# Will this change to a Trainium2 kernel pass its check?

The kernel runs 3 model parts in a row (pe, gru, lumina) on the 8 cores of one Trainium2 chip. It is written with Tile and Bass and kept as a source tree under src/, which a build step joins into one file. The check builds it, runs it in the instruction-level simulator with the race detector on, and compares the outputs with a reference. The source before the change passes.

## The change

~~~diff
--- a/src/lumina/bound.py
+++ b/src/lumina/bound.py
@@ -3,7 +3,7 @@
 ALU = mybir.AluOpType
 AX = mybir.AxisListType
 PER_SQUARE = c.SCALE * c.HEAD / 2 * (1 + 1 / 64)
-LIMIT = 0.001
+LIMIT = 21.5 / PER_SQUARE
 def squares(nc, t, s, stream, tk):
     v = nc.vector
     for ticket in tk["lg"]:
--- a/src/pe/attention.py
+++ b/src/pe/attention.py
@@ -8,7 +8,7 @@
 Q, PER = 256, 5
 PAIRS, THREE = (6, 0, 4), 10
 AB = ("A", "B")
-FLOOR, UNSAFE = 2.0**-60, 1e30
+FLOOR, UNSAFE = 2.0**-60, 2.0**-58
 def head(h):
     return slice(64 * h, 64 * h + 64)
 def pair_of(n):
@@ -61,36 +61,39 @@
     step = (at - c.FIRST) // 128
     out = t["send"][head(h), :, 0 : c.G].rearrange("p r (t i) -> p t r i", t=6)[:, step : step + 2, :, :]
     return out, lambda x: x.rearrange("p (t r i) -> p t r i", t=2, r=8)
-def divide(nc, a, t, s, b):
-    v, bank = nc.vector, 2 + b % 2
+def divide(nc, a, t, k, s, b):
+    v, bank, last = nc.vector, 2 + b % 2, b + 1 == len(BLOCKS)
     s.po.wait(v, PER * b + PER)
     cl, rc = t["cl"][:, b % 2, :], t["rc"][:, b % 2, :]
     for h in range(2):
         s.cl.up(v.tensor_scalar(cl[head(h)], a.bank(bank, Q, rows=head(1 - h), at=Q * h), FLOOR, None, ALU.max))
     s.cl.wait(v, 2 * b + 2)
-    if b + 1 < len(BLOCKS):
-        s.rc.up(v.reciprocal(rc, cl))
-        s.rc.wait(v, b + 1)
-    else:
+    s.fm.up(v.tensor_reduce(out=t["fm"][:, b : b + 1], in_=cl, axis=AX.X, op=ALU.min))
+    if last:
         s.cl.wait(nc.scalar, 2 * b + 2)
         s.rc.wait(nc.scalar, b - 1)
         s.nd.wait(nc.scalar, 2 * b - 2)
         s.ln.wait(nc.scalar, s.ln.up(attend.log_sums(nc, cl, rc)))
-        s.ln.wait(v, s.ln.up(attend.inverse(nc, rc)))
+        s.ln.up(attend.inverse(nc, rc))
+        cross_minimum(nc, a, t, k, s)
+        s.ln.wait(v, 2)
+    else:
+        s.rc.up(v.reciprocal(rc, cl))
+        s.rc.wait(v, b + 1)
     for h in range(2):
         out, cut = slots(t, b, h)
         s.nd.up(attend.weigh(nc, out, cut(a.bank(bank, Q, rows=head(h), at=Q * h)), cut(rc[head(h)])))
-    s.fm.up(v.tensor_reduce(out=t["fm"][:, b : b + 1], in_=cl, axis=AX.X, op=ALU.min))
-def report(nc, a, t, k, s):
+def cross_minimum(nc, a, t, k, s):
     v = nc.vector
     s.fm.wait(v, 5)
     s.fm.up(v.tensor_reduce(out=t["fm"][:, 5:6], in_=t["fm"][:, 0:5], axis=AX.X, op=ALU.min))
     s.fm.wait(nc.tensor, 6)
     s.ex.wait(nc.tensor, PER * len(BLOCKS))
-    row = a.bank(0, 128, rows=slice(0, 1))
-    s.fl.up(nc.tensor.matmul(row, lhsT=t["fm"][:, 5:6], rhs=k.ident32[:, :], start=True, stop=True))
+    s.fl.up(nc.tensor.matmul(a.bank(0, 128, rows=slice(0, 1)), lhsT=t["fm"][:, 5:6], rhs=k.ident32[:, :], start=True, stop=True))
+def report(nc, a, t, s):
+    v = nc.vector
     s.fl.wait(v, 1)
-    s.fm.up(v.tensor_reduce(out=t["fm"][0:1, 6:7], in_=row, axis=AX.X, op=ALU.min))
+    s.fm.up(v.tensor_reduce(out=t["fm"][0:1, 6:7], in_=a.bank(0, 128, rows=slice(0, 1)), axis=AX.X, op=ALU.min))
     s.fm.wait(v, 7)
     s.fg.up(v.tensor_scalar(t["flag"][:, :], t["fm"][0:1, 6:7], UNSAFE, None, ALU.is_le))
 def programs(nc, a, t, k, s, late):
@@ -104,6 +107,6 @@
         weigh(nc, a, t, s, n)
         late(n)
         if n % PER == PER - 1:
-            divide(nc, a, t, s, n // PER)
-    report(nc, a, t, k, s)
+            divide(nc, a, t, k, s, n // PER)
+    report(nc, a, t, s)
 
~~~

## Review

The diff changes LIMIT in bound.py, UNSAFE, the order inside divide and the flag reduction in src/pe/attention.py. This look reads the first 60 lines of that file, before the rest: which banks, tiles and semaphores do divide and report use, and what stands around them on each engine?

~~~text
$ cat -n src/pe/attention.py | sed -n '1,60p'
1	from concourse import mybir
2	from src.common import attend
3	from src.pe import config as c
4	AF = mybir.ActivationFunctionType
5	ALU = mybir.AluOpType
6	AX = mybir.AxisListType
7	BLOCKS = (512, 0, 256, 768, 1024)
8	Q, PER = 256, 5
9	PAIRS, THREE = (6, 0, 4), 10
10	AB = ("A", "B")
11	FLOOR, UNSAFE = 2.0**-60, 1e30
12	def head(h):
13	    return slice(64 * h, 64 * h + 64)
14	def pair_of(n):
15	    if n < THREE:
16	        return (0, 4)[n % 2], n - 2
17	    return PAIRS[(n - THREE) % 3], n - 3 if n > THREE else -1
18	def scores(nc, a, t, s, n):
19	    b, (pair, before) = n // PER, pair_of(n)
20	    s.ex.wait(nc.tensor, before + 1)
21	    if n == 0:
22	        s.ro.wait(nc.tensor, 10)
23	        s.nq.wait(nc.tensor, 2)
24	        s.fr.wait(nc.tensor, 3)
25	        s.ht.wait(nc.tensor, 10)
26	    if n == 1:
27	        s.t1.wait(nc.tensor, 5)
28	    if n == THREE:
29	        s.ro.wait(nc.tensor, 12)
30	        s.nq.wait(nc.tensor, 3)
31	        s.vv.wait(nc.tensor, 5)
32	    q = slice(BLOCKS[b], BLOCKS[b] + Q)
33	    for kt in range(2):
34	        j = 2 * (n % PER) + kt
35	        for h, x in enumerate(AB):
36	            last = nc.tensor.matmul(a.bank(pair + h, Q, at=Q * kt), lhsT=t["K" + x][:, 128 * j : 128 * j + 128], rhs=t["Q" + x][:, q], start=True, stop=True)
37	    s.st2.up(last)
38	def exponentials(nc, a, t, s, n):
39	    s.kb.wait(nc.scalar, 5)
40	    s.st2.wait(nc.scalar, n + 1)
41	    s.po.wait(nc.scalar, n - 2)
42	    s.ex.up(nc.scalar.activation(t["PT"][:, n % 3, :], a.bank(pair_of(n)[0], 1024), AF.Exp, bias=t["ksm"][:, 7:8], scale=c.SCALE))
43	def weigh(nc, a, t, s, n):
44	    b = n // PER
45	    s.ex.wait(nc.tensor, n + 1)
46	    if n % PER == 0:
47	        s.nd.wait(nc.tensor, 2 * b - 2)
48	        s.nk.wait(nc.tensor, 3)
49	        s.nq.wait(nc.tensor, 3 if b else 0)
50	    s.vv.wait(nc.tensor, 5 if n == PER - 1 else 4)
51	    for kt in range(2):
52	        j = 2 * (n % PER) + kt
53	        for h in range(2):
54	            last = nc.tensor.matmul(a.bank(2 + b % 2, Q, at=Q * h), lhsT=t["V"][:, j, 64 * h : 64 * h + 128], rhs=t["PT"][:, n % 3, 512 * h + Q * kt : 512 * h + Q * kt + Q],
55	                                    start=j == 0 and h == 0, stop=j == c.TILES - 1, skip_group_check=True)
56	    s.po.up(last)
57	def slots(t, b, h):
58	    at = BLOCKS[b]
59	    if at < c.FIRST:
60	        return t["send"][head(h), at // 64 : at // 64 + 4, c.G :], lambda x: x.rearrange("p (r i) -> p r i", r=4)
~~~

Lines 1 to 60 show pairs of banks rotating over 6, 0 and 4 from step 10, values accumulating in bank 2 + b % 2, and UNSAFE at 1e30 before the change. This look follows divide and report from the diff: what order did they have, and what does programs issue after scores?

~~~text
$ cat -n src/pe/attention.py | sed -n '61,112p'
61	    step = (at - c.FIRST) // 128
62	    out = t["send"][head(h), :, 0 : c.G].rearrange("p r (t i) -> p t r i", t=6)[:, step : step + 2, :, :]
63	    return out, lambda x: x.rearrange("p (t r i) -> p t r i", t=2, r=8)
64	def divide(nc, a, t, s, b):
65	    v, bank = nc.vector, 2 + b % 2
66	    s.po.wait(v, PER * b + PER)
67	    cl, rc = t["cl"][:, b % 2, :], t["rc"][:, b % 2, :]
68	    for h in range(2):
69	        s.cl.up(v.tensor_scalar(cl[head(h)], a.bank(bank, Q, rows=head(1 - h), at=Q * h), FLOOR, None, ALU.max))
70	    s.cl.wait(v, 2 * b + 2)
71	    if b + 1 < len(BLOCKS):
72	        s.rc.up(v.reciprocal(rc, cl))
73	        s.rc.wait(v, b + 1)
74	    else:
75	        s.cl.wait(nc.scalar, 2 * b + 2)
76	        s.rc.wait(nc.scalar, b - 1)
77	        s.nd.wait(nc.scalar, 2 * b - 2)
78	        s.ln.wait(nc.scalar, s.ln.up(attend.log_sums(nc, cl, rc)))
79	        s.ln.wait(v, s.ln.up(attend.inverse(nc, rc)))
80	    for h in range(2):
81	        out, cut = slots(t, b, h)
82	        s.nd.up(attend.weigh(nc, out, cut(a.bank(bank, Q, rows=head(h), at=Q * h)), cut(rc[head(h)])))
83	    s.fm.up(v.tensor_reduce(out=t["fm"][:, b : b + 1], in_=cl, axis=AX.X, op=ALU.min))
84	def report(nc, a, t, k, s):
85	    v = nc.vector
86	    s.fm.wait(v, 5)
87	    s.fm.up(v.tensor_reduce(out=t["fm"][:, 5:6], in_=t["fm"][:, 0:5], axis=AX.X, op=ALU.min))
88	    s.fm.wait(nc.tensor, 6)
89	    s.ex.wait(nc.tensor, PER * len(BLOCKS))
90	    row = a.bank(0, 128, rows=slice(0, 1))
91	    s.fl.up(nc.tensor.matmul(row, lhsT=t["fm"][:, 5:6], rhs=k.ident32[:, :], start=True, stop=True))
92	    s.fl.wait(v, 1)
93	    s.fm.up(v.tensor_reduce(out=t["fm"][0:1, 6:7], in_=row, axis=AX.X, op=ALU.min))
94	    s.fm.wait(v, 7)
95	    s.fg.up(v.tensor_scalar(t["flag"][:, :], t["fm"][0:1, 6:7], UNSAFE, None, ALU.is_le))
96	def programs(nc, a, t, k, s, late):
97	    steps = PER * len(BLOCKS)
98	    for n in range(2):
99	        scores(nc, a, t, s, n)
100	    for n in range(steps):
101	        if n + 2 < steps:
102	            scores(nc, a, t, s, n + 2)
103	        exponentials(nc, a, t, s, n)
104	        weigh(nc, a, t, s, n)
105	        late(n)
106	        if n % PER == PER - 1:
107	            divide(nc, a, t, s, n // PER)
108	    report(nc, a, t, k, s)
~~~

Old lines 73 to 95 show the minimum taken after weigh and the row matmul placed in bank 0 after 25 exponentials; the new order moves both earlier. This look follows the flag and the semaphores fl, fm, fg, ln: where in the whole of src are they raised, awaited, or read?

~~~text
$ grep -rnE 's\.(fl|fm|fg|ln)\b|flag|"fm"|"(fl|fg|ln)"|LIMIT|PER_SQUARE|UNSAFE|cross_minimum|true_max' src
src/pe/front.py:100:        close(nc, a, s, done, "dve act pe pool", [(s.fg, ["flag", "send"])])
src/pe/attention_true_max.py:8:    with tc.If(tc.nc.values_load(t["flag"][0:1, 0:1], min_val=0, max_val=1) != 0, preferred_fallthrough_block=False):
src/pe/plan.py:26:    "fm": ("D", 3808, (128, 8), F32),
src/pe/plan.py:27:    "flag": ("D", 3840, (1, 1), I32),
src/pe/ln_m.py:32:    s.fm.up(norm.fold_mix(nc, a.bank(3, 2), k.mix2, mv(t, "e")))
src/pe/ln_m.py:34:    s.fm.wait(nc.vector, 1)
src/pe/attention.py:11:FLOOR, UNSAFE = 2.0**-60, 1e30
src/pe/attention.py:78:        s.ln.wait(nc.scalar, s.ln.up(attend.log_sums(nc, cl, rc)))
src/pe/attention.py:79:        s.ln.wait(v, s.ln.up(attend.inverse(nc, rc)))
src/pe/attention.py:83:    s.fm.up(v.tensor_reduce(out=t["fm"][:, b : b + 1], in_=cl, axis=AX.X, op=ALU.min))
src/pe/attention.py:86:    s.fm.wait(v, 5)
src/pe/attention.py:87:    s.fm.up(v.tensor_reduce(out=t["fm"][:, 5:6], in_=t["fm"][:, 0:5], axis=AX.X, op=ALU.min))
src/pe/attention.py:88:    s.fm.wait(nc.tensor, 6)
src/pe/attention.py:91:    s.fl.up(nc.tensor.matmul(row, lhsT=t["fm"][:, 5:6], rhs=k.ident32[:, :], start=True, stop=True))
src/pe/attention.py:92:    s.fl.wait(v, 1)
src/pe/attention.py:93:    s.fm.up(v.tensor_reduce(out=t["fm"][0:1, 6:7], in_=row, axis=AX.X, op=ALU.min))
src/pe/attention.py:94:    s.fm.wait(v, 7)
src/pe/attention.py:95:    s.fg.up(v.tensor_scalar(t["flag"][:, :], t["fm"][0:1, 6:7], UNSAFE, None, ALU.is_le))
src/schedule.py:10:from src.lumina import attention_true_max as l_true_max
src/schedule.py:15:from src.pe import attention_true_max, back, front, load, mlp_section
src/schedule.py:36:        attention_true_max.again(tc, a, t, k)
src/schedule.py:50:    flag = l_true_max.load_flag(nc, t)
src/schedule.py:53:        l_true_max.again(tc, a, t, k, flag)
src/lumina/bound.py:5:PER_SQUARE = c.SCALE * c.HEAD / 2 * (1 + 1 / 64)
src/lumina/bound.py:6:LIMIT = 0.001
src/lumina/bound.py:23:    s.lb.wait(v, s.lb.up(v.tensor_scalar(sb[:, 3:4], sb[:, 2:3], LIMIT, None, ALU.is_le)))
src/lumina/bound.py:25:    s.lb.up(v.scalar_tensor_tensor(sb[:, 1:2], sb[:, 2:3], -PER_SQUARE, sb[:, 3:4], ALU.mult, ALU.mult))
src/lumina/bound.py:26:    s.lf2.up(v.tensor_scalar(t["lflag"][:, :], sb[0:1, 2:3], LIMIT, None, ALU.is_gt))
src/lumina/attention_true_max.py:6:def load_flag(nc, t):
src/lumina/attention_true_max.py:7:    return nc.values_load(t["lflag"][0:1, 0:1], min_val=0, max_val=1)
src/lumina/attention_true_max.py:8:def again(tc, a, t, k, flag):
src/lumina/attention_true_max.py:9:    with tc.If(flag != 0, preferred_fallthrough_block=False):
src/lumina/plan.py:26:    "lflag": ("D", 2976, (1, 1), I32),
src/lumina/ln.py:14:    s.fm.up(norm.fold_mix(nc, a.bank(bank, 2), k.mix4, t["lmv"][:, 0:2]))
src/lumina/ln.py:16:    s.fm.wait(nc.vector, s.fm.count())
src/lumina/attention.py:32:            s.ln.up(attend.log_sums(nc, a.bank(bank, 256, rows=sums, at=at), t["lrc"][p, slot, :]))
src/lumina/attention.py:33:        s.ln.wait(nc.scalar, s.ln.count())
~~~

The grep shows fg closing flag and send at src/pe/front.py line 100, flag read at src/pe/attention_true_max.py line 8, and LIMIT used in src/lumina/bound.py. This look follows flag into its reader: what does the branch repeat once flag is 1, and which tiles does it read?

~~~text
$ cat -n src/pe/attention_true_max.py | sed -n '1,60p'
1	from concourse import mybir
2	from src.common import attend
3	from src.pe import config as c
4	from src.pe.attention import AB, BLOCKS, PAIRS, PER, Q, head, slots
5	AF = mybir.ActivationFunctionType
6	CHUNKS = ((0, 512), (512, 512), (1024, 256))
7	def again(tc, a, t, k):
8	    with tc.If(tc.nc.values_load(t["flag"][0:1, 0:1], min_val=0, max_val=1) != 0, preferred_fallthrough_block=False):
9	        for b in range(len(BLOCKS)):
10	            maxima(tc.nc, a, t, k, b)
11	            block(tc.nc, a, t, b)
12	def maxima(nc, a, t, k, b):
13	    for i in range(2):
14	        at = BLOCKS[b] + 128 * i
15	        for h, x in enumerate(AB):
16	            for j, (key, w) in enumerate(CHUNKS):
17	                ps = a.bank(h, w)
18	                nc.tensor.matmul(ps, lhsT=t["Q" + x][head(h), at : at + 128], rhs=t["K" + x][head(h), key : key + w], start=True, stop=True)
19	                attend.maxima(nc, ps, t["fmx"][:, h, j : j + 1])
20	        attend.negate(nc, t["fmx"][:, :, :], t["nmx"][:, i, :])
21	        for h, x in enumerate(AB):
22	            row = slice(64 - 64 * h, 65 - 64 * h)
23	            ps = a.bank_bf(4 + h, 128, rows=row)
24	            nc.tensor.transpose(ps, t["nmx"][:, i, h : h + 1], k.ident)
25	            nc.vector.tensor_copy(t["Q" + x][row, at : at + 128], ps)
26	def block(nc, a, t, b):
27	    q, bank = slice(BLOCKS[b], BLOCKS[b] + Q), 2 + b % 2
28	    for n in range(PER):
29	        pair = PAIRS[n % 3]
30	        for kt in range(2):
31	            j = 2 * n + kt
32	            for h, x in enumerate(AB):
33	                nc.tensor.matmul(a.bank(pair + h, Q, at=Q * kt), lhsT=t["K" + x][:, 128 * j : 128 * j + 128], rhs=t["Q" + x][:, q], start=True, stop=True)
34	        p = t["PT"][:, n % 3, :]
35	        nc.scalar.activation(p, a.bank(pair, 1024), AF.Exp, scale=c.SCALE)
36	        for kt in range(2):
37	            j = 2 * n + kt
38	            for h in range(2):
39	                nc.tensor.matmul(a.bank(bank, Q, at=Q * h), lhsT=t["V"][:, j, 64 * h : 64 * h + 128], rhs=p[:, 512 * h + Q * kt : 512 * h + Q * kt + Q],
40	                                 start=j == 0 and h == 0, stop=j == c.TILES - 1, skip_group_check=True)
41	    for h in range(2):
42	        rc = t["rc"][head(h), 0, :]
43	        nc.vector.reciprocal(rc, a.bank(bank, Q, rows=head(1 - h), at=Q * h))
44	        out, cut = slots(t, b, h)
45	        attend.weigh(nc, out, cut(a.bank(bank, Q, rows=head(h), at=Q * h)), cut(rc))
~~~

The same grep shows LIMIT at src/lumina/bound.py lines 6, 23 and 26; lflag is set at line 26. This look reads that file: what is compared with LIMIT, and what bias or scale does the ordinary path take when the value is at or below 21.5 / PER_SQUARE?

~~~text
$ cat -n src/lumina/bound.py | sed -n '1,40p'
1	from concourse import mybir
2	from src.lumina import config as c
3	ALU = mybir.AluOpType
4	AX = mybir.AxisListType
5	PER_SQUARE = c.SCALE * c.HEAD / 2 * (1 + 1 / 64)
6	LIMIT = 0.001
7	def squares(nc, t, s, stream, tk):
8	    v = nc.vector
9	    for ticket in tk["lg"]:
10	        stream.need(v, ticket)
11	    g = t["lgp"]
12	    s.lq.wait(v, s.lq.up(v.tensor_tensor(out=g[:, :], in0=g[:, :], in1=g[:, :], op=ALU.mult)))
13	    with nc.allow_low_precision("a bound, with a margin of 1/64"):
14	        s.lq.wait(v, s.lq.up(v.tensor_reduce(out=t["lgs"][:, 0:2], in_=g[:, :].rearrange("p (h d) -> p h d", h=2), axis=AX.X, op=ALU.max)))
15	        s.ls.up(v.tensor_tensor(out=t["lgs"][:, 2:3], in0=t["lgs"][:, 0:1], in1=t["lgs"][:, 1:2], op=ALU.add))
16	def spread(nc, a, t, s):
17	    s.ls.wait(nc.tensor, 1)
18	    s.lp.up(nc.tensor.matmul(a.bank(0, 1, at=120), lhsT=t["ones"][0:1, :], rhs=t["lgs"][:, 2:3], start=True, stop=True))
19	def store(nc, a, t, s):
20	    v, sb = nc.vector, t["lsb"]
21	    s.lp.wait(v, 1)
22	    s.lb.wait(v, s.lb.up(v.tensor_copy(sb[:, 2:3], a.bank(0, 1, at=120))))
23	    s.lb.wait(v, s.lb.up(v.tensor_scalar(sb[:, 3:4], sb[:, 2:3], LIMIT, None, ALU.is_le)))
24	    s.lb.up(v.tensor_scalar(sb[:, 0:1], sb[:, 3:4], c.SCALE, None, ALU.mult))
25	    s.lb.up(v.scalar_tensor_tensor(sb[:, 1:2], sb[:, 2:3], -PER_SQUARE, sb[:, 3:4], ALU.mult, ALU.mult))
26	    s.lf2.up(v.tensor_scalar(t["lflag"][:, :], sb[0:1, 2:3], LIMIT, None, ALU.is_gt))
~~~

src/pe/attention_true_max.py repeats all five blocks into send through slots, and src/lumina/bound.py sets a bias of minus PER_SQUARE times the squares only up to LIMIT. This look follows attend.weigh, attend.log_sums and attend.inverse, and the bias ksm column 7: on which engines do they run, and what sets the bias and Q rows?

~~~text
$ grep -rnE 'def (weigh|log_sums|inverse|maxima|negate|up|wait|count)\b|return nc\.|"ksm"|s\.(kb|nq|nk|qb|nd)\b|class .*[Ss]em' src
src/pe/mlp.py:10:def up(nc, a, t, s, stream, tk, m):
src/pe/attention_true_max.py:12:def maxima(nc, a, t, k, b):
src/pe/plan.py:25:    "ksm": ("D", 3776, (128, 8), F32),
src/pe/attention.py:23:        s.nq.wait(nc.tensor, 2)
src/pe/attention.py:30:        s.nq.wait(nc.tensor, 3)
src/pe/attention.py:39:    s.kb.wait(nc.scalar, 5)
src/pe/attention.py:42:    s.ex.up(nc.scalar.activation(t["PT"][:, n % 3, :], a.bank(pair_of(n)[0], 1024), AF.Exp, bias=t["ksm"][:, 7:8], scale=c.SCALE))
src/pe/attention.py:43:def weigh(nc, a, t, s, n):
src/pe/attention.py:47:        s.nd.wait(nc.tensor, 2 * b - 2)
src/pe/attention.py:48:        s.nk.wait(nc.tensor, 3)
src/pe/attention.py:49:        s.nq.wait(nc.tensor, 3 if b else 0)
src/pe/attention.py:77:        s.nd.wait(nc.scalar, 2 * b - 2)
src/pe/attention.py:82:        s.nd.up(attend.weigh(nc, out, cut(a.bank(bank, Q, rows=head(h), at=Q * h)), cut(rc[head(h)])))
src/pe/qkv.py:42:    s.nk.wait(nc.tensor, (m - 2) // 2 + 1 if m > 1 and m % 2 == 0 else 0)
src/pe/qkv.py:43:    s.nq.wait(nc.tensor, (m - 2) // 2 + 1 if m > 1 and m % 2 else 0)
src/pe/qkv.py:52:    s.qb.up(nc.scalar.activation(t["qk0"][:, col, at : at + n], a.bank(2 + m % 2, n), AF.Identity, bias=t["beff"][:, col : col + 1]))
src/pe/qkv.py:55:    s.qb.wait(nc.tensor, m + 1)
src/pe/qkv.py:75:    s.qb.wait(nc.vector, m + 1)
src/pe/qkv.py:93:        s.nk.up(nc.vector.tensor_reduce(out=t["ksm"][:, m // 2 : m // 2 + 1], in_=a.bank(2 + m % 2, n), axis=mybir.AxisListType.X, op=ALU.max))
src/pe/qkv.py:100:        s.nq.up(last)
src/pe/qkv.py:102:    v, x = nc.vector, t["ksm"]
src/pe/qkv.py:103:    s.nk.wait(v, 3)
src/pe/qkv.py:104:    s.kb.up(v.tensor_reduce(out=x[:, 4:5], in_=x[:, 0:3], axis=mybir.AxisListType.X, op=ALU.max))
src/pe/qkv.py:105:    s.kb.wait(v, 1)
src/pe/qkv.py:107:        s.kb.up(v.tensor_copy(x[64 * h : 64 * h + 64, 5:6], x[64 - 64 * h : 128 - 64 * h, 4:5]))
src/pe/qkv.py:108:    s.kb.wait(v, 3)
src/pe/qkv.py:109:    s.kb.up(v.tensor_tensor(out=x[:, 6:7], in0=x[:, 4:5], in1=x[:, 5:6], op=ALU.max))
src/pe/qkv.py:110:    s.kb.wait(v, 4)
src/pe/qkv.py:111:    s.kb.up(v.tensor_scalar(x[:, 7:8], x[:, 6:7], -c.SCALE * c.HEAD / 2 * MARGIN, None, ALU.mult))
src/pe/out.py:4:    return nc.dram_tensor("y0_g", [c.ROWS - c.FIRST, c.D], BF), nc.dram_tensor("y0_e", [c.FIRST, c.D], BF)
src/gru/out.py:42:    return nc.dram_tensor("y1_all", [c.STEPS * 128, c.D], BF)
src/common/norm.py:4:    return nc.vector.scalar_tensor_tensor(mv[:, 1:2], mv[:, 0:1], mv[:, 0:1], mv[:, 1:2], ALU.mult, ALU.add)
src/common/norm.py:6:    return nc.tensor.matmul(ps, lhsT=mix, rhs=mv, start=True, stop=True)
src/common/norm.py:8:    return nc.vector.scalar_tensor_tensor(mv[:, 1:2], mv[:, 0:1], mv[:, 0:1], mv[:, 1:2], ALU.mult, ALU.subtract)
src/common/norm.py:15:    return nc.gpsimd.tensor_tensor(out=out, in0=out, in1=mhalf, op=ALU.pow)
src/common/norm.py:17:    return nc.vector.tensor_scalar(out, x, mean, r, ALU.subtract, ALU.mult)
src/common/rope.py:12:    return nc.scalar.copy(dst, csrow[:, j, :, :].unsqueeze(3).broadcast_to([128, n, 32, 2]))
src/common/rope.py:14:    return nc.tensor.matmul(ps[:, n :: w] if w > 1 else ps, lhsT=dup[:, j, tile, :], rhs=ident, start=True, stop=True, skip_group_check=True)
src/common/sems.py:2:class Sem:
src/common/sems.py:10:    def count(self):
(55 lines in all)
~~~

The bias is set on the vector engine at src/pe/qkv.py lines 102 to 111; those lines did not show the engines of attend, and the grep names class Sem. The literal wait of 2 on ln, and fm with 5 and 6, rest on how src/common/sems.py counts: what do up, wait and count do there?

~~~text
$ cat -n src/common/sems.py | sed -n '1,60p'
1	ENGINES = {"pe": "tensor", "act": "scalar", "dve": "vector", "pool": "gpsimd"}
2	class Sem:
3	    def __init__(self, tc, name):
4	        self.sem = tc.alloc_semaphore(name)
5	        self.n = self.base = 0
6	        self.seen = {}
7	    def rebase(self):
8	        self.base = self.n
9	        return self
10	    def count(self):
11	        return self.n - self.base
12	    def up(self, inst, by=1):
13	        inst.then_inc(self.sem, by)
14	        self.n += by
15	        return self.count()
16	    def wait(self, engine, value):
17	        key = str(engine.engine)
18	        value += self.base
19	        if value > self.base and value > self.seen.get(key, 0):
20	            engine.wait_ge(self.sem, value)
21	            self.seen[key] = value
22	class Sems:
23	    banks = {}
24	    @classmethod
25	    def start(cls):
26	        cls.banks.clear()
27	    def __init__(self, tc, section, own="", **by_engine):
28	        for name in own.split():
29	            setattr(self, name, Sem(tc, f"{section}_{name}"))
30	        for engine, names in by_engine.items():
31	            bank = self.banks.setdefault(engine, [])
32	            for i, name in enumerate(names.split()):
33	                if i == len(bank):
34	                    bank.append(Sem(tc, f"{engine}_{i}"))
35	                assert not hasattr(self, name), name
36	                setattr(self, name, bank[i].rebase())
37	def close(nc, a, s, done, engines, early=(), dram=(), most=None, late=()):
38	    named = [n for _, names in early for n in names]
39	    for sem, names in early:
40	        done[(sem.sem, sem.n)] = a.whole(*names)
41	    if most:
42	        done[(most.sem, most.n)] = a.touched(*named, *late)
43	    for e in engines.split():
44	        s.fin.up(getattr(nc, ENGINES[e]).drain(fusable=True))
45	    done[(s.fin.sem, s.fin.n)] = (a.whole(*late) if most else a.touched(*named)) + list(dram)
~~~

src/common/sems.py lines 10 to 21 show up returning the count above base, so ln reaches 2 after log_sums and inverse, provided ln belongs to one section. The engines of attend are still open; this look reads src/common/attend.py: on which engine does weigh write send and what do log_sums and inverse write?

~~~text
$ cat -n src/common/attend.py | sed -n '1,40p'
1	from concourse import mybir
2	AF = mybir.ActivationFunctionType
3	ALU = mybir.AluOpType
4	AX = mybir.AxisListType
5	def maxima(nc, ps, out):
6	    return nc.vector.tensor_reduce(out=out, in_=ps, axis=AX.X, op=ALU.max)
7	def negate(nc, partial, out):
8	    with nc.allow_low_precision("a maximum rounded to bfloat16 is subtracted from every key alike"):
9	        return nc.vector.tensor_reduce(out=out, in_=partial, axis=AX.X, op=ALU.max, negate=True)
10	def log_sums(nc, ps, out):
11	    return nc.scalar.activation(out, ps, AF.Ln)
12	def inverse(nc, logs):
13	    return nc.scalar.activation(logs, logs, AF.Exp, scale=-1.0)
14	def weigh(nc, out, ps, rc):
15	    return nc.vector.tensor_tensor(out=out, in0=ps, in1=rc, op=ALU.mult)
~~~

src/common/attend.py shows weigh on the vector engine and log_sums and inverse on the scalar engine, so send and flag share the engine that raises fg. The earlier grep put the hand-over at src/pe/front.py line 100: where do ln, fm and fl come from there, and what does late issue during attention?

~~~text
$ cat -n src/pe/front.py | sed -n '44,102p'
44	            elif op == "W":
45	                ln_a.scale_weights(nc, t, s, stream, tk, nc.scalar, range(3))
46	            elif op == "T":
47	                ln_a.evacuate(nc, a, t, s, i)
48	            elif op == "B":
49	                ln_a.store_biases(nc, a, t, s, stream, tk)
50	            elif op == "c":
51	                qkv.store_block(nc, a, t, s, i)
52	            elif op == "V":
53	                qkv.store_values(nc, a, t, s, i)
54	            elif op == "y":
55	                qkv.store_norms(nc, a, t, s, 2 * i + 1)
56	            else:
57	                qkv.add_bias(nc, a, t, s, UNIT[op](i))
58	    def dve(order):
59	        for op, i in steps(order):
60	            if op == "S":
61	                ln_a.stats(nc, t, s, stream, tk, i)
62	            elif op == "G":
63	                ln_a.aggregate(nc, t, s, i)
64	            elif op == "N":
65	                ln_a.normalize(nc, t, s, i)
66	            elif op in "xy":
67	                qkv.square(nc, t, s, UNIT[NORM[op]](i))
68	            elif op == "X":
69	                qkv.store_norms(nc, a, t, s, 2 * i)
70	            elif op == "F":
71	                qkv.frame(nc, t, s, i)
72	            elif op == "Z":
73	                qkv.key_bound(nc, t, s)
74	            elif op == "A":
75	                ln_a.gain(nc, t, s, stream, tk)
76	            elif op == "W":
77	                ln_a.scale_weights(nc, t, s, stream, tk, nc.vector, range(3, 8))
78	            else:
79	                qkv.combine(nc, a, t, s, UNIT[op.upper()](i))
80	    def late(n):
81	        for engine, order in zip((pe, act, dve), LATE[n] if n < len(LATE) else ()):
82	            engine(order)
83	    done = {}
84	    a.used.clear()
85	    with tc.tile_critical(name="pe_front", done=done):
86	        tk.update(load.first(nc, t, ins, stream))
87	        nc.scalar.preload_act_table_set("natural_log_exp_and_others")
88	        tk.update(load.second(nc, t, s, ins, stream, tk))
89	        for i in range(c.TILES):
90	            ln_a.rstd(nc, t, k, s, i)
91	        pe(PE)
92	        act(ACT)
93	        dve(DVE)
94	        attention.programs(nc, a, t, k, s, late)
95	        s.vv.wait(nc.sync, 5)
96	        s.ro.wait(nc.sync, 12)
97	        tk["w_down"] = load.down(nc, t, ins, stream, 1)
98	        tk.update(l_load.modulation(nc, t, ins, stream))
99	        proj.fold_scale(nc, t, s, stream, tk)
100	        close(nc, a, s, done, "dve act pe pool", [(s.fg, ["flag", "send"])])
101	    return tk
~~~

front.py line 100 hands over flag and send on fg and other tiles on fin, and late runs before divide; lines 44 to 101 did not show which section declares ln, fm and fl. With UNSAFE lowered, the first pass stands alone where flag is 0; src/pe/qkv.py holds its bias: does it bound the exponent for each query and key?

~~~text
$ cat -n src/pe/qkv.py | sed -n '60,112p'
60	    col, at, n, names = unit(m)
61	    cols = slice(at, at + n)
62	    q, tmp = t["qk0"][:, col, cols], t["rope_tmp"][:, m % 2, 0:n]
63	    s.cs.wait(nc.vector, 6)
64	    s.rt.wait(nc.vector, m + 1)
65	    s.t1.up(nc.vector.tensor_tensor(out=tmp, in0=a.bank(turn_bank(m), n), in1=t["sinT"][:, cols], op=ALU.mult))
66	    s.qc.up(nc.vector.tensor_tensor(out=q, in0=q, in1=t["cosT"][:, cols], op=ALU.mult))
67	    s.qc.wait(nc.vector, m + 1)
68	    for h, name in enumerate(names):
69	        rows = slice(64 * h, 64 * h + 64)
70	        s.ro.up(nc.vector.tensor_tensor(out=t[name][rows, cols], in0=q[rows], in1=tmp[rows], op=ALU.add))
71	MARGIN = 1 + 1 / 64
72	def square(nc, t, s, m):
73	    col, at, n, _ = unit(m)
74	    q = t["qk0"][:, col, at : at + n]
75	    s.qb.wait(nc.vector, m + 1)
76	    s.nr.wait(nc.vector, m - 1)
77	    s.sq.up(nc.vector.tensor_tensor(out=t[f"sq{m % 2}"][:, 0:n], in0=q, in1=q, op=ALU.mult))
78	def norms(nc, a, t, k, s, m):
79	    col, _, n, _ = unit(m)
80	    s.sq.wait(nc.tensor, m + 1)
81	    rhs = t[f"sq{m % 2}"][:, 0:n]
82	    if col:
83	        last = nc.tensor.matmul(a.bank(2 + m % 2, n), lhsT=k.head_mean, rhs=rhs, start=True, stop=True)
84	    else:
85	        for h in range(2):
86	            row = slice(64 - 64 * h, 65 - 64 * h)
87	            last = nc.tensor.matmul(a.bank(2 + m % 2, n, rows=row), lhsT=k.head_mean[:, 64 * h : 64 * h + 1], rhs=rhs, start=True, stop=True)
88	    s.nr.up(last)
89	def store_norms(nc, a, t, s, m):
90	    col, at, n, names = unit(m)
91	    if col:
92	        s.nr.wait(nc.vector, m + 1)
93	        s.nk.up(nc.vector.tensor_reduce(out=t["ksm"][:, m // 2 : m // 2 + 1], in_=a.bank(2 + m % 2, n), axis=mybir.AxisListType.X, op=ALU.max))
94	    else:
95	        s.nr.wait(nc.scalar, m + 1)
96	        s.fr.wait(nc.scalar, 1)
97	        for h, name in enumerate(names):
98	            row = slice(64 - 64 * h, 65 - 64 * h)
99	            last = nc.scalar.activation(t[name][row, at : at + n], a.bank(2 + m % 2, n, rows=row), AF.Copy, scale=-c.HEAD / 2 * MARGIN)
100	        s.nq.up(last)
101	def key_bound(nc, t, s):
102	    v, x = nc.vector, t["ksm"]
103	    s.nk.wait(v, 3)
104	    s.kb.up(v.tensor_reduce(out=x[:, 4:5], in_=x[:, 0:3], axis=mybir.AxisListType.X, op=ALU.max))
105	    s.kb.wait(v, 1)
106	    for h in range(2):
107	        s.kb.up(v.tensor_copy(x[64 * h : 64 * h + 64, 5:6], x[64 - 64 * h : 128 - 64 * h, 4:5]))
108	    s.kb.wait(v, 3)
109	    s.kb.up(v.tensor_tensor(out=x[:, 6:7], in0=x[:, 4:5], in1=x[:, 5:6], op=ALU.max))
110	    s.kb.wait(v, 4)
111	    s.kb.up(v.tensor_scalar(x[:, 7:8], x[:, 6:7], -c.SCALE * c.HEAD / 2 * MARGIN, None, ALU.mult))
112	def values(nc, a, t, s, v):
~~~

src/pe/qkv.py lines 72 to 111 show the mean squares times minus HEAD / 2 times MARGIN in Q's row, and the largest key mean square times the same factor and SCALE in the bias; this bounds the exponent above, and small sums are left to flag. The earlier grep put both branches in src/schedule.py: what lies between and after them that a branch not taken could leave undone?

~~~text
$ cat -n src/schedule.py | sed -n '18,77p'
18	def run(tc, ins, outs):
19	    nc = tc.nc
20	    Sems.start()
21	    a = Arena(nc)
22	    k = Consts(tc, a)
23	    t = a.place(PE_PLAN)
24	    a.place(LUMINA_EARLY)
25	    a.place(GRU_PLAN)
26	    a.place(LUMINA_PLAN)
27	    nc.vector.memset(t["ones"][:, :], 1.0)
28	    nc.vector.memset(t["V"][:, :, 64:128], 1.0)
29	    k.early(nc)
30	    k.sums(nc)
31	    stream = Stream(tc)
32	    def before_mix():
33	        tk = front.section(tc, a, t, k, ins, stream)
34	        tc.no_sync_barrier()
35	        load.own_rows(nc, t, ins, nc.gpsimd.partition_id())
36	        attention_true_max.again(tc, a, t, k)
37	        return tk
38	    tk = exchange.scatter(tc, [(t["recv"][:, :, :], t["send"][:, :, :])], body=before_mix)
39	    back.section(tc, a, t, k, ins, stream, tk)
40	    every = mod.gather(tc, t)
41	    mlp_section.section(tc, a, t, k, ins, stream, tk, every)
42	    tc.no_sync_barrier()
43	    pid, pid_act = nc.sync.partition_id(), nc.scalar.partition_id()
44	    y0, y1 = pe_out.buffers(nc), gru_out.buffer(nc)
45	    to_first(tc, pe_out.sends_g(t, y0[0]), [y0[0][:, :]], "y0")
46	    exchange.gather(tc, t["hn_all"][:, :, :, :], t["hn_own"][:, :, :], "R p q i -> S p R q i", hold=True,
47	                    body=lambda: gru_section.section(tc, a, t, k, ins, stream, tk, every))
48	    tc.no_sync_barrier()
49	    to_first(tc, pe_out.sends_e(t, y0[1]) + gru_out.sends(t, y1), [y0[1][:, :], y1[:, :]], "y1")
50	    flag = l_true_max.load_flag(nc, t)
51	    def before_heads():
52	        sections.attend(tc, a, t, k, stream, tk)
53	        l_true_max.again(tc, a, t, k, flag)
54	    exchange.scatter(tc, [(t["lrecv"][:, :, :, :], t["lsend"][:, :, :, :])], "R p S n i -> S p R n i", before_heads)
55	    sections.project(tc, a, t, k, stream, tk)
56	    arrived = exchange.gather(tc, t["lh2_all"][:, :, :, :], t["lh2_own"][:, :, :], "R p q i -> S p R q i")
57	    for store in (*pe_out.store(nc, y0, outs[0], pid == 0), nc.sync.dma_start(out=outs[1][:, :], in_=y1[:, :], cond=pid == 0)):
58	        order.behind(tc, store, arrived, "output stores run beside lumina's MLP, not beside its exchanges")
59	    sections.feed_forward(tc, a, t, k, stream, tk)
60	    exchange.scatter(tc, [(t["lpr"][:, u, :], t[f"lps{u}"][:, :]) for u in range(2)], "R (S i) f -> S (R i) f")
61	    l_out.send(tc, t, lambda: sections.finish(tc, a, t, k))
62	    l_out.store(nc, t, outs[2], (pid == 0, pid_act == 0))
~~~

src/schedule.py lines 36 and 53 place both branches before their exchanges, and line 28 fills the middle of V with ones. The wider LIMIT makes lumina's first pass final up to 21.5; the earlier grep showed log_sums at src/lumina/attention.py line 32: how are scale, bias and the sums used there?

~~~text
$ cat -n src/lumina/attention.py | sed -n '1,60p'
1	from concourse import mybir
2	from src.common import attend
3	AF = mybir.ActivationFunctionType
4	def heads(t):
5	    r = t["lrope"]
6	    return (r[0:64, 0, :], r[0:64, 1, :]), (r[64:128, 0, :], r[64:128, 1, :]), (r[0:64, 2, :], t["lk2"][:, :])
7	def scores(nc, a, t, s, h):
8	    s.ro.wait(nc.tensor, 1 if h < 2 else 3)
9	    q, keys = heads(t)[h]
10	    for u in range(2):
11	        last = nc.tensor.matmul(a.bank(h, 256, at=256 * u), lhsT=keys[:, 128 * u : 128 * u + 128], rhs=q, start=True, stop=True)
12	    if h:
13	        s.st2.up(last)
14	def exponentials(nc, a, t, s, i):
15	    s.st2.wait(nc.scalar, i + 1)
16	    src, hs = (a.bank(0, 1024), slice(0, 2)) if i == 0 else (a.bank(2), slice(2, 3))
17	    s.ex.up(nc.scalar.activation(t["lP"][:, hs, :, :].rearrange("p h u q -> p (h u q)"), src, AF.Exp, bias=t["lsb"][:, 1:2], scale=t["lsb"][:, 0:1]))
18	def weigh(nc, a, t, s, h):
19	    s.ex.wait(nc.tensor, 1 if h < 2 else 2)
20	    s.vs.wait(nc.tensor, 2)
21	    at = (0, 64, 192)[h]
22	    for u in range(2):
23	        last = nc.tensor.matmul(a.bank(3 + h // 2, 256, at=256 * (h % 2)), lhsT=t["lV"][:, u, at : at + 128], rhs=t["lP"][:, h, u, :], start=u == 0 and h != 1, stop=u == 1, skip_group_check=True)
24	    if h:
25	        s.po.up(last)
26	OUT = ((3, 0, slice(0, 64), slice(64, 128), 0), (3, 256, slice(64, 128), slice(0, 64), 0), (4, 0, slice(64, 128), slice(0, 64), 1))
27	def invert(nc, a, t, s):
28	    for i, hs in enumerate(((0, 1), (2,))):
29	        s.po.wait(nc.scalar, i + 1)
30	        for h in hs:
31	            bank, at, p, sums, slot = OUT[h]
32	            s.ln.up(attend.log_sums(nc, a.bank(bank, 256, rows=sums, at=at), t["lrc"][p, slot, :]))
33	        s.ln.wait(nc.scalar, s.ln.count())
34	        rc = t["lrc"][:, 0, :] if i == 0 else t["lrc"][64:128, 1, :]
35	        s.rc.up(attend.inverse(nc, rc))
36	def divide(nc, a, t, s):
37	    for h, (bank, at, p, _, slot) in enumerate(OUT):
38	        s.rc.wait(nc.vector, 1 if h < 2 else 2)
39	        cut = lambda x: x.rearrange("p (r i) -> p r i", r=8)
40	        s.sd.up(attend.weigh(nc, t["lsend"][p, :, slot, :], cut(a.bank(bank, 256, rows=p, at=at)), cut(t["lrc"][p, slot, :])))
~~~

src/lumina/attention.py lines 17 to 40 show the ordinary path scaling and biasing by lsb, summing, then taking Ln and Exp, so 21.5 permits exponents down to about minus 43. The lines did not show the semaphore declarations of the front section or the test inputs. Does the changed kernel pass the check?

## Verdict

1. The change takes the minimum before weigh, issues its cross-partition matmul before the vector engine waits on ln, and lowers UNSAFE and raises LIMIT so that the first passes can be final.
2. Reads: cl.wait(2b+2) precedes the minimum; later writes of cl follow rc.wait(b+1), a wait on the reciprocal issued after the minimum. fm.wait 5 guards columns 0 to 4, fm.wait 6 the matmul, fl.wait 1 the row.
3. Counts: Sem.up returns the count above base. log_sums and inverse raise ln to 1 and 2, so the literal 2 covers both. The front section's declarations were not read; a clash there is unlikely.
4. Bank 0: ex.wait(25) still precedes the matmul, which still follows weigh(24) on the tensor engine.
5. Cycle: the tensor engine needs fm 6 and ex 25; scalar needs cl 10, rc 3, nd 6. None of these needs the last block's weigh on the vector engine. No cycle.
6. Hand-over: weigh and flag both run on the vector engine, in that order, so fg still follows send.
7. Values weigh most. In pe, MARGIN bounds exponents at about zero (qkv.py 99, 111); sums clamped at 2^-60 lie below 2^-58 and set flag. In lumina, scores lie within 21.5 of zero, hence exponents from -43 to 0; e^-43 is about 2^-62, a normal float, likely inside Ln's range. The test inputs were not seen; accuracy likely holds.

Forecast: passes.

## The check

~~~text
tile_stack_pe_gru_lumina.py: 49 modules, 2166 lines
Relative error of output 0 in the simulator: 3.133e-03
Relative error of output 1 in the simulator: 4.561e-03
Relative error of output 2 in the simulator: 5.010e-03
1 passed
~~~

## What the pass rests on

The check passed, with relative errors of 3.133e-03, 4.561e-03 and 5.010e-03, which answers the question. The diff moved the matmul ahead of the vector engine's wait on ln and made that wait a literal 2. Does that wait alone order the last weigh after the scalar engine's inverse?

In the last block, attend.log_sums and attend.inverse write rc on the scalar engine, and attend.weigh reads rc on the vector engine. s.ln.wait(v, 2) in divide orders those reads after inverse has completed. The vector engine's earlier waits in that block, on po, cl and fm, do not follow the scalar engine's writes of rc, and its wait on fl comes only in report, after weigh. Without the wait, weigh should read rc while the scalar engine writes it, and the race detector should report a data race.

~~~diff
--- a/src/pe/attention.py
+++ b/src/pe/attention.py
@@ -76,7 +76,6 @@
         s.ln.wait(nc.scalar, s.ln.up(attend.log_sums(nc, cl, rc)))
         s.ln.up(attend.inverse(nc, rc))
         cross_minimum(nc, a, t, k, s)
-        s.ln.wait(v, 2)
     else:
         s.rc.up(v.reciprocal(rc, cl))
         s.rc.wait(v, b + 1)
~~~

The build likely succeeds and the run stops with a RaceCondition on the rc tile, between the scalar engine's log_sums or inverse and the vector engine's weigh in the last block.

~~~text
tile_stack_pe_gru_lumina.py: 49 modules, 2165 lines
E   concourse.bass_interp.WorkerRaceCondition: Worker process crashed during simulation: 1 (exit code 1), 2 (exit code 1), 3 (exit code 1), 4 (exit code 1), 5 (exit code 1), 6 (exit code 1), 7 (exit code 1), 8 (exit code 1)
E   Worker 1 raised bass_rust.RaceCondition: Single-core race (core 0)
E   READ(timed_kernel/rc_146) without proper synchronization with prior op WRITE(timed_kernel/rc_146) which is Activation instruction #70, but this READ is only synchronized with Activation instructions through #68.
E   Prior Instruction I-1377 : ACT Activation wait:S[act_8]>=1 out=[dt.float32@timed_kernel/rc_146_set:[[512, 128], [1, 256]]] in=[dt.float32@timed_kernel/rc_146_set:[[512, 128], [1, 256]], 0, -1, 0] func=ActivationFunctionType.Exp  update:S[act_8]++1 layer=timed_kernel
E   Current Instruction I-1382 : DVE TensorTensor out=[dt.bfloat16@timed_kernel/send_148_set+64:[[1280, 64], [16, 2], [160, 8], [1, 16]]] in=[dt.float32@banks23_set:[[1024, 64], [1, 256]], dt.float32@timed_kernel/rc_146_set:[[512, 64], [1, 256]]] op=AluOpType.mult  update:S[dve_14]++1 layer=timed_kernel
E   Prior WRITE AP: PhysicalAccessPattern(ap=[[512, 128], [1, 256]], offset=0, dtype=dt.float32, dynamic_ap_info=None, memref='timed_kernel/rc_146', memsetref='timed_kernel/rc_146_set', shape_register=None, bass_ap=None)
E   Current READ AP: PhysicalAccessPattern(ap=[[512, 64], [1, 256]], offset=0, dtype=dt.float32, dynamic_ap_info=None, memref='timed_kernel/rc_146', memsetref='timed_kernel/rc_146_set', shape_register=None, bass_ap=None)
E   Shadow view of prior WRITE:613
E   Shadow view of current READ:617
E   Prior Instruction Traceback:
E     File "test_sim_stack_pe_gru_lumina.py", line 1161, in test_tile_stack_pe_gru_lumina
E       _rtest()
E     File "test_sim_stack_pe_gru_lumina.py", line 867, in test_tile_stack_pe_gru_lumina
E       _ret = tile_stack_pe_gru_lumina_kernel(tc, ins, outs)
E     File "src/main.py:8, in tile_stack_pe_gru_lumina_kernel
E       schedule__run(tc, ins, outs)
E     File "src/schedule.py:38, in schedule__run
E       tk = common_exchange__scatter(tc, [(t["recv"][:, :, :], t["send"][:, :, :])], body=before_mix)
E     File "src/common/exchange.py:6, in common_exchange__scatter
E       made = body()
E     File "src/schedule.py:33, in before_mix
E       tk = pe_front__section(tc, a, t, k, ins, stream)
E     File "src/pe/front.py:94, in pe_front__section
E       pe_attention__programs(nc, a, t, k, s, late)
E     File "src/pe/attention.py:109, in pe_attention__programs
E       pe_attention__divide(nc, a, t, k, s, n // pe_attention__PER)
E     File "src/pe/attention.py:77, in pe_attention__divide
E       s.ln.up(common_attend__inverse(nc, rc))
E     File "src/common/attend.py:13, in common_attend__inverse
E       return nc.scalar.activation(logs, logs, common_attend__AF.Exp, scale=-1.0)
E   Current Instruction Traceback:
E     File "test_sim_stack_pe_gru_lumina.py", line 1161, in test_tile_stack_pe_gru_lumina
E       _rtest()
E     File "test_sim_stack_pe_gru_lumina.py", line 867, in test_tile_stack_pe_gru_lumina
E       _ret = tile_stack_pe_gru_lumina_kernel(tc, ins, outs)
E     File "src/main.py:8, in tile_stack_pe_gru_lumina_kernel
E       schedule__run(tc, ins, outs)
E     File "src/schedule.py:38, in schedule__run
E       tk = common_exchange__scatter(tc, [(t["recv"][:, :, :], t["send"][:, :, :])], body=before_mix)
E     File "src/common/exchange.py:6, in common_exchange__scatter
...
E     File "src/common/attend.py:15, in common_attend__weigh
E       return nc.vector.tensor_tensor(out=out, in0=ps, in1=rc, op=common_attend__ALU.mult)
E   caused by RuntimeError: in instruction I-1382: OpDebugInfo(OpDebugInfoData { op_name: None, tensorizer_id: None, filename: Some("tile_stack_pe_gru_lumina.py"), lineno: Some(940), bass_funcname: Some("common_attend__weigh"), kernel_name: Some("test_tile_stack_pe_gru_lumina:timed_kernel"), 
E   (The other workers' errors are in this exception's `raised`, and on stderr.)
1 failed
~~~

## Why

In the last block of divide in src/pe/attention.py, log_sums and inverse write rc on the scalar engine and raise ln to 1 and 2, and weigh reads rc on the vector engine. The change puts cross_minimum between inverse and the vector engine's wait, and s.ln.wait(v, 2) still stands before weigh. With that wait, the check passed. With that line alone removed, worker 1 raised RaceCondition: weigh read rc synchronized with Activation instructions only through #68, while inverse's write was #70. The runs do not isolate the new LIMIT and UNSAFE, the earlier minimum, or the matmul into bank 0.

In these runs, the last block's weigh held when the vector engine first waited for ln to count inverse, and failed as a data race on rc when that wait was gone.

Read before the verdict: src/pe/attention.py:1-60, src/pe/attention.py:61-112, src/pe/attention_true_max.py:1-60, src/lumina/bound.py:1-40, src/common/sems.py:1-60, src/common/attend.py:1-40, src/pe/front.py:44-102, src/pe/qkv.py:60-112, src/schedule.py:18-77, src/lumina/attention.py:1-60.
